# Will this change to a Trainium2 kernel pass its check?

The kernel runs 3 model parts in a row (switch, bloom560, glmedge) on the 8 cores of one Trainium2 chip. It is written with Tile and Bass and kept as a source tree under src/, which a build step joins into one file. The check builds it, runs it in the instruction-level simulator with the race detector on, and compares the outputs with a reference. The source before the change passes.

## The change

~~~diff
--- a/src/common/exchange.py
+++ b/src/common/exchange.py
@@ -2,32 +2,38 @@
 from concourse.replica_groups import get_cc_xor_peer_info
 from src.common.arena import BF
 from src.common.kernel import CORES
-def exchange(k, parts, **pattern):
-    sent = k.nc.gpsimd.remote_dma_broadcast_local_sem_inc * len(parts)
-    with k.tc.collective(replica_groups=CORES, shared_outs=[out for out, _ in parts], sems=len(parts) + 1) as cc:
+def exchange(k, parts, then=None, moves=(), **pattern):
+    n, sent = len(parts), k.nc.gpsimd.remote_dma_broadcast_local_sem_inc * len(parts)
+    outs = [out for out, _ in parts] + [every for _, every, _ in moves]
+    with k.tc.collective(replica_groups=CORES, shared_outs=outs, sems=n + 1 + len(moves)) as cc:
         for (out, in_), sem in zip(parts, cc.sems):
-            inc = cc.remote_dma_broadcast_einops(out, in_, remote_sem=sem, local_sem=cc.sems[-1], **pattern)
+            inc = cc.remote_dma_broadcast_einops(out, in_, remote_sem=sem, local_sem=cc.sems[n], **pattern)
             cc.wait_inc(sem, inc, acquire=[out])
-        cc.wait_inc(cc.sems[-1], sent, acquire_for_writing=[in_ for _, in_ in parts], block_collective=True)
+        cc.wait_inc(cc.sems[n], sent, acquire_for_writing=[in_ for _, in_ in parts], block_collective=True)
+        if then:
+            then()
+            send_to_rank0(k, cc, moves, cc.sems[n + 1 :])
 def on_rank0(k, work):
     for arm in k.tc.SwitchCoreId([mybir.EngineType.SP], n=128):
         if arm.logical % 8 == 0:
             work()
 def to_rank0(k, moves):
-    tc = k.tc
-    with tc.collective(replica_groups=CORES, shared_outs=[every for _, every, _ in moves], sems=len(moves), stream=moves[0][0].tensor.name) as cc:
-        for arm in tc.SwitchCoreId([mybir.EngineType.Pool], n=128):
-            rank = arm.logical % 8
-            if rank:
-                peer = get_cc_xor_peer_info(arm.logical, rank, node_id_4=arm.node_id_4)
-                route = dict(pid=peer.peer_pid, routing_id=peer.peer_routing_id, dma_engine_mask=peer.peer_dma_mask)
-                for (part, _, place), sem in zip(moves, cc.sems):
-                    cc.remote_dma(place(rank), part, remote_sem=sem, **route)
-                continue
+    with k.tc.collective(replica_groups=CORES, shared_outs=[every for _, every, _ in moves], sems=len(moves), stream=moves[0][0].tensor.name) as cc:
+        send_to_rank0(k, cc, moves, cc.sems, barrier=True)
+def send_to_rank0(k, cc, moves, sems, barrier=False):
+    for arm in k.tc.SwitchCoreId([mybir.EngineType.Pool], n=128):
+        rank = arm.logical % 8
+        if rank:
+            peer = get_cc_xor_peer_info(arm.logical, rank, node_id_4=arm.node_id_4)
+            route = dict(pid=peer.peer_pid, routing_id=peer.peer_routing_id, dma_engine_mask=peer.peer_dma_mask)
+            for (part, _, place), sem in zip(moves, sems):
+                cc.remote_dma(place(rank), part, remote_sem=sem, **route)
+            continue
+        if barrier:
             cc.wait_entry_barrier(synchronizes=[])
-            masks = [get_cc_xor_peer_info(arm.logical ^ r, r, node_id_4=arm.node_id_4).peer_dma_mask for r in range(1, 8)]
-            for (_, every, _), sem in zip(moves, cc.sems):
-                cc.wait_inc(sem, sum(mask.bit_count() for mask in masks), acquire=[every])
+        masks = [get_cc_xor_peer_info(arm.logical ^ r, r, node_id_4=arm.node_id_4).peer_dma_mask for r in range(1, 8)]
+        for (_, every, _), sem in zip(moves, sems):
+            cc.wait_inc(sem, sum(mask.bit_count() for mask in masks), acquire=[every])
 class Rows:
     def __init__(self, k, tile, out):
         self.k, self.tile = k, tile
@@ -47,9 +53,9 @@
     def own(self):
         for tile, _, cols in self.tiles:
             self.k.nc.scalar.dma_start(out=self.out[0:16, cols], in_=tile[0:16, :])
-    def send(self):
+    def moves(self):
         place = lambda every: lambda rank: every[16 * rank : 16 * rank + 16, :]
-        to_rank0(self.k, [(tile[0:16, :], every[:, :], place(every)) for tile, every, _ in self.tiles])
+        return [(tile[0:16, :], every[:, :], place(every)) for tile, every, _ in self.tiles]
     def store(self):
         for _, every, cols in self.tiles:
             self.k.nc.sync.dma_start(out=self.out[16:, cols], in_=every[16:, :])
--- a/src/common/stream.py
+++ b/src/common/stream.py
@@ -1,4 +1,4 @@
-RING = 16
+RING = 8
 class Stream:
     def __init__(self, tc):
         self.queue = tc.nc.sync
--- a/src/glmedge/front.py
+++ b/src/glmedge/front.py
@@ -17,17 +17,18 @@
     one = dve(v.tensor_copy(a.y1b[:, lo:mid], a.ps[:, lo:mid]))
     finished(k, dve, "y1b")
     dve.wait(v, one)
-    first = dve(mean_square(nc, v, a.junk3[:], a.y1b[:, lo:mid], R, a.r3[:, 0:1]))
+    dve.wait(v, dve(mean_square(nc, v, a.junk3[:], a.y1b[:, lo:mid], R, a.r3[:, 0:1])))
+    first = dve(v.tensor_scalar(a.r3[:, 0:1], a.r3[:, 0:1], EPS, None, op0=ALU.add))
     beside()
-    dve.wait(v, first)
     pe.wait(s, done[1])
-    act.wait(v, act(mean_square(nc, s, a.gate3[:, 0:512], a.ps[:, mid:hi], R, a.r3[:, 1:2])))
-    total = dve(v.tensor_scalar(a.r3[:, 0:1], a.r3[:, 0:1], a.r3[:, 1:2], EPS, op0=ALU.add, op1=ALU.add))
+    squared = act(mean_square(nc, s, a.gate3[:, 0:512], a.ps[:, mid:hi], R, a.r3[:, 1:2]))
+    act.wait(v, squared)
     two = dve(v.tensor_copy(a.y1b[:, mid:hi], a.ps[:, mid:hi]))
     finished(k, dve, "y1b")
-    dve.wait(s, total)
-    act.wait(s, act(s.activation(a.r3[:, 0:1], a.r3[:, 0:1], ACTF.Ln)))
-    rstd = act(s.activation(a.r3[:, 0:1], a.r3[:, 0:1], ACTF.Exp, scale=-0.5))
+    act.wait(s, squared)
+    dve.wait(s, first)
+    act.wait(s, act(s.activation(a.r3[:, 1:2], a.r3[:, 1:2], ACTF.Ln, bias=a.r3[:, 0:1])))
+    rstd = act(s.activation(a.r3[:, 0:1], a.r3[:, 1:2], ACTF.Exp, scale=-0.5))
     dve.wait(v, two)
     return rstd
 def scale(k, rstd):
--- a/src/schedule.py
+++ b/src/schedule.py
@@ -30,9 +30,7 @@
         y1.send()
         glm.feed(k)
         on_rank0(k, lambda: (y1.own(), y1.store()))
-        exchange(k, [(a.parts3_0[:], a.part3_0[:]), (a.parts3_1[:], a.part3_1[:])], rearrange="R (S j) f -> S (R j) f", sizes=dict(j=16))
-        glm.finish(k)
-        y2.own()
-        y2.send()
+        parts = [(a.parts3_0[:], a.part3_0[:]), (a.parts3_1[:], a.part3_1[:])]
+        exchange(k, parts, lambda: (glm.finish(k), y2.own()), y2.moves(), rearrange="R (S j) f -> S (R j) f", sizes=dict(j=16))
         on_rank0(k, y2.store)
 
--- a/src/switch/outproj.py
+++ b/src/switch/outproj.py
@@ -21,10 +21,13 @@
     for i, (lo, hi) in enumerate(WIDE):
         pe.wait(s, ticks[i])
         squared = act(mean_square(nc, s, a.junk_s[:, lo:hi], a.ps[:, lo:hi], D, a.rr[:, i : i + 1]))
-    act.wait(v, squared)
-    dve.wait(s, dve(v.tensor_scalar(a.rr[:, 0:1], a.rr[:, 0:1], a.rr[:, 1:2], EPS, op0=ALU.add, op1=ALU.add)))
-    act.wait(s, act(s.activation(a.rr[:, 0:1], a.rr[:, 0:1], ACTF.Ln)))
-    rstd = act(s.activation(a.rr[:, 0:1], a.rr[:, 0:1], ACTF.Exp, scale=-0.5))
+        if i == 0:
+            act.wait(v, squared)
+            first = dve(v.tensor_scalar(a.rr[:, 0:1], a.rr[:, 0:1], EPS, None, op0=ALU.add))
+    act.wait(s, squared)
+    dve.wait(s, first)
+    act.wait(s, act(s.activation(a.rr[:, 1:2], a.rr[:, 1:2], ACTF.Ln, bias=a.rr[:, 0:1])))
+    rstd = act(s.activation(a.rr[:, 0:1], a.rr[:, 1:2], ACTF.Exp, scale=-0.5))
     warm(k, 6, 6)
     act.wait(v, rstd)
     act.wait(s, rstd)
@@ -37,5 +40,4 @@
             rows = a.ps[:, 1024 * (h + 1) + lo : 1024 * (h + 1) + hi]
             pe.wait(eng, pe(nc.tensor.matmul(rows, a.sel[:, h, :], a.h1[:, lo:hi], start=True, stop=True)))
             c(copy(a.sent[:, h, lo:hi], rows))
-    warm(k, 6, 9)
 
--- a/src/switch/route.py
+++ b/src/switch/route.py
@@ -9,6 +9,7 @@
     st.load(a.gown, a.gown[:], src(g, k.pid_sp * 256, (2048, 4), (8, 32), (1, 8)))
 def masks(k):
     nc, a, v, dve, ps = k.nc, k.a, k.nc.vector, k.dve, k.a.bank(7)
+    warm(k, 6, 1)
     v.tensor_copy(a.gownf[:], a.gown[:])
     v.tensor_scalar(a.mall[:], a.gall[:], 0.0, None, op0=ALU.not_equal)
     dve.wait(v, dve(v.tensor_scalar(a.counti[:, 1:2], a.counti[:, 0:1], 2, 7, op0=ALU.logical_shift_right, op1=ALU.bitwise_and)))
@@ -18,7 +19,6 @@
     v.tensor_copy(a.mine[:, 0:1], a.sums[:, bass.ds(k.pid, 1)])
     dve.wait(v, dve(v.tensor_scalar(a.owner[:], a.count[:, 0:8].unsqueeze(2).broadcast_to([128, 8, 16]), a.core[:], None, op0=ALU.is_equal)))
     dve.wait(nc.tensor, dve(v.tensor_tensor(a.split[:], a.owner[:, :, 0:8], a.sums[:].unsqueeze(1).broadcast_to([128, 8, 8]), op=ALU.mult)))
-    warm(k, 6, 2)
     nc.tensor.matmul(ps[:, 0:8], a.below[:], a.mown[:], start=True, stop=True)
     nc.tensor.matmul(ps[:, 16:17], a.owner[:].rearrange("p d j -> p (d j)"), a.mine[:, 0:1], start=True, stop=True)
     k.pe.wait(v, k.pe(nc.tensor.matmul(ps[0:1, 64:128], a.ones[:, 0:1], a.split[:].rearrange("p r c -> p (r c)"), start=True, stop=True)))
--- a/src/switch/sections.py
+++ b/src/switch/sections.py
@@ -109,15 +109,16 @@
         outproj.begin(k)
         touch(k, pe="wo1", act="sent", dve="h1", bank=6, spare=5)
         warm(k, 6, 2)
-        ticks = outproj.project(k)
-        outproj.select(k, ticks)
+        constants.build_rows(k)
+        route.gated(k)
+        k.dve(k.nc.vector.tensor_copy(a.gm1f[:], a.gm1[:]))
+        ready = route.receiver(k)
+        outproj.select(k, outproj.project(k))
         finished(k, k.act, "sent")
         finished(k, k.dve, "sent")
         resume(k)
-        constants.build_rows(k)
-        route.gated(k)
-        k.dve(k.nc.vector.tensor_copy(a.gm1f[:], a.gm1[:]))
-        route.turn(k, route.receiver(k))
+        route.turn(k, ready)
+        warm(k, 6, 8)
 def expert(k):
     nc, a = k.nc, k.a
     with section(
@@ -127,8 +128,8 @@
         dve="ps gm1f hc relu1 hid1 eo back alibi2 slope2 ga2 gx2 gm2 bm2 ga2f gx2f gm2f bm2f wqkv2 wext2",
         pool="hid1 alibi2",
     ):
-        touch(k, pe="compact", act="hc relu1", dve="hid1")
-        warm(k, 5, 5)
+        touch(k, pe="compact", act="hc relu1", dve="hid1", spare=5)
+        warm(k, 6, 5)
         tail = k.pool(nc.gpsimd.memset(a.hid1[:, :, experts.SLOTS :], 0.0))
         got_down = load.load_expert(k, "down")
         bloom_load.load_out_projection(k, (1,))
~~~

## Review

The change merges the last exchange and the move to rank 0 into one collective, halves RING, and reorders the routing and output projection code. The diff hunk for src/switch/sections.py begins near line 109. This reading is to find out which tiles are opened by each section of src/switch/sections.py around dispatch and expert, and where route and constants calls stand before the change.

~~~text
$ cat -n src/switch/sections.py | sed -n '1,80p'
1	from src.bloom560 import load as bloom_load
2	from src.bloom560 import prepare
3	from src.common import columns, constants
4	from src.common.norm import LN_EXP
5	from src.common.order import finished, section
6	from src.common.stream import landed, rest, resume
7	from src.common.warm import touch, warm
8	from src.switch import attention, experts, front, load, outproj, qkv, route
9	def attend(k):
10	    nc, a = k.nc, k.a
11	    with section(
12	        k, "switch_attention",
13	        pe="ps ident zeros x1all h1t w_raw qa1 qb1 k1 p1 pt1 v1 nat1 flip",
14	        act="ps x1all junk_s r1 ga1f h1t qf1 k1 v1 s1 negm1 p1 pt1 mix1",
15	        dve="ps ga1 ga1f x1all junk_v r1 h1t side sides k1 qf1 qa1 qb1 bias_a bias_b s1 negm1 pt1 rec1 nat1 mix1",
16	        pool=constants.ALL + " gx2 bx2 wext2 v1 mix1",
17	    ):
18	        nc.scalar.preload_act_table_set(LN_EXP)
19	        k.find_half()
20	        first = constants.begin(k)
21	        k.pool.wait(nc.tensor, first)
22	        warm(k, 3, 10)
23	        got_x = front.load_x(k, 0) | front.load_x(k, 1)
24	        got_c = columns.direct(k, a.ga1, "switch_g_a", 6)
25	        got_x |= front.load_x(k, 2)
26	        got_w = qkv.load_w(k, (qkv.K,))
27	        got_x |= front.load_x(k, 3)
28	        got_w |= qkv.load_w(k, (qkv.Q, qkv.V))
29	        x = front.Tokens(k, got_x)
30	        sides = constants.sides(k, first)
31	        for i in range(4):
32	            x.square(i)
33	            if i % 2:
34	                x.rstd(i // 2)
35	        nc.vector.wait_ge(*got_c)
36	        gain = k.dve(nc.vector.tensor_copy(a.ga1f[:], a.ga1[:]))
37	        k.dve.wait(nc.scalar, gain)
38	        for i in range(4):
39	            x.scale(i)
40	            if i % 2:
41	                x.turn(i // 2)
42	        k.find_index()
43	        got_b = load.load_bias(k)
44	        load.load_out_projection(k)
45	        load.load_own_tokens(k)
46	        route.load_gates(k)
47	        columns.direct(k, a.gm1, "switch_g_m", 6)
48	        load.load_expert(k, "gate")
49	        load.load_expert(k, "up")
50	        x.square(4)
51	        k.dve.wait(nc.vector, gain)
52	        x.out(0, 1)
53	        x.square(5)
54	        x.rstd(2)
55	        x.out(0, 0)
56	        x.out(0, 2)
57	        landed(nc.tensor, got_w[qkv.K])
58	        first_k = qkv.project(k, qkv.K, 0, x)
59	        landed(nc.tensor, got_w[qkv.Q])
60	        first_q = qkv.project(k, qkv.Q, 0, x)
61	        x.square(6)
62	        x.square(7)
63	        x.rstd(3)
64	        for i in range(4, 8):
65	            x.scale(i)
66	            if i % 2:
67	                x.turn(i // 2)
68	        k.dve.wait(nc.gpsimd, k.dve.n)
69	        ones = k.pool(nc.gpsimd.memset(a.v1[:, :, :, 64:65], 1.0))
70	        late = constants.build(k)
71	        zeros = k.pool(nc.gpsimd.memset(a.mix1[:], 0.0))
72	        bloom_load.load_qkv(k, prepare.zero(k))
73	        bloom_load.load_vectors(k)
74	        columns.load_turned(k)
75	        bloom_load.load_up(k, (0,))
76	        keys = [qkv.keys(k, 0, first_k, on_act=True)]
77	        for b in range(3):
78	            x.out(1, b)
79	        landed(nc.tensor, got_w[qkv.V])
80	        keys[0][0].wait(nc.tensor, keys[0][1])
~~~

This reading is to find out how dispatch and expert in src/switch/sections.py open their tiles and calls.

~~~text
$ cat -n src/switch/sections.py | sed -n '81,160p'
81	        qkv.project_v(k, 0, x, range(2))
82	        second_k = qkv.project(k, qkv.K, 1, x)
83	        queries = qkv.queries(k, 0, first_q, on_act=True)
84	        k.dve.wait(nc.vector, sides)
85	        own = qkv.own(k, 0, queries)
86	        first_v = qkv.project_v(k, 0, x, range(2, 4))
87	        keys.append(qkv.keys(k, 1, second_k, on_act=True))
88	        first_v = qkv.values(k, 0, first_v, ones)
89	        for ticket in got_b:
90	            nc.vector.wait_ge(*ticket)
91	        k.pool.wait(nc.vector, zeros)
92	        k.pool.wait(nc.scalar, zeros)
93	        k.pool.wait(nc.tensor, late)
94	        attention.Attention(k, x, ones, {0: [*keys, (k.dve, own)], 1: [(k.act, first_v)]}).run()
95	def dispatch(k):
96	    a = k.a
97	    with section(
98	        k, "switch_dispatch",
99	        pe="ps ident selg compact xo got1 wo1 sel h1 zeros below mown owner mine ones split blocks nrowb",
100	        act="ps zeros junk_s rr h1",
101	        dve="ps gown gownf mown rank sel pos16 selg gall mall sums mine core owner split nrow nrowb cnt ncmax row16 same16 counti gm1 gm1f val compact count comb expand h1 rr",
102	    ):
103	        rest(k, "mix1")
104	        bloom_load.load_up(k, (1,))
105	        bloom_load.load_out_projection(k, (0,))
106	        route.masks(k)
107	        route.sender(k)
108	        finished(k, k.dve, "flag")
109	        outproj.begin(k)
110	        touch(k, pe="wo1", act="sent", dve="h1", bank=6, spare=5)
111	        warm(k, 6, 2)
112	        ticks = outproj.project(k)
113	        outproj.select(k, ticks)
114	        finished(k, k.act, "sent")
115	        finished(k, k.dve, "sent")
116	        resume(k)
117	        constants.build_rows(k)
118	        route.gated(k)
119	        k.dve(k.nc.vector.tensor_copy(a.gm1f[:], a.gm1[:]))
120	        route.turn(k, route.receiver(k))
121	def expert(k):
122	    nc, a = k.nc, k.a
123	    with section(
124	        k, "switch_experts",
125	        pe="ps sent_in compact hc w_e_gate w_e_up hid1 w_e_down expand eo zeros",
126	        act="ps zeros gm1f hc relu1 eo back wraw2 ga2f wqkv2",
127	        dve="ps gm1f hc relu1 hid1 eo back alibi2 slope2 ga2 gx2 gm2 bm2 ga2f gx2f gm2f bm2f wqkv2 wext2",
128	        pool="hid1 alibi2",
129	    ):
130	        touch(k, pe="compact", act="hc relu1", dve="hid1")
131	        warm(k, 5, 5)
132	        tail = k.pool(nc.gpsimd.memset(a.hid1[:, :, experts.SLOTS :], 0.0))
133	        got_down = load.load_expert(k, "down")
134	        bloom_load.load_out_projection(k, (1,))
135	        bloom_load.load_up(k, (3, 4, 5, 6))
136	        ready = experts.compaction(k)
137	        aside = prepare.alongside(k)
138	        hid = experts.gate_up(k, ready, aside)
139	        for _ in aside:
140	            pass
141	        experts.expand(k, hid, experts.down(k, hid, tail, got_down))
~~~

The diff also halves RING in src/common/stream.py from 16 to 8. This reading is to find out how RING is used there to assign semaphores and what resume, rest and landed do.

~~~text
$ cat -n src/common/stream.py | sed -n '1,70p'
1	RING = 16
2	class Stream:
3	    def __init__(self, tc):
4	        self.queue = tc.nc.sync
5	        self.ring = [tc.alloc_semaphore(f"load{i}") for i in range(RING)]
6	        self.next, self.counts, self.done = 0, [0] * RING, {}
7	    def reset(self):
8	        self.counts, self.done = [0] * RING, {}
9	    def load(self, tensor, out, in_):
10	        i = self.next
11	        self.next = (i + 1) % RING
12	        sem = self.ring[i]
13	        if self.counts[i]:
14	            self.queue.wait_ge(sem, self.counts[i])
15	        self.queue.dma_start(out=out, in_=in_).then_inc(sem, 16)
16	        self.counts[i] += 16
17	        self.done.setdefault((sem, self.counts[i]), []).append(tensor[:])
18	        return sem, self.counts[i]
19	def landed(engine, *tickets):
20	    for sem, count in tickets:
21	        engine.wait_ge(sem, count)
22	def rest(k, name):
23	    k.stream.load(getattr(k.a, name), k.a.first_column(name)[0:1, :], k.ins["bloom560_b_o"][0:1].unsqueeze(0))
24	def resume(k):
25	    k.act.wait(k.stream.queue, k.act.n)
26	    k.dve.wait(k.stream.queue, k.dve.n)
~~~

Within a section, stream reuse waits on its own earlier load, and dispatch keeps ps, selg, compact and row16 among its tiles. Open hazards: shared bytes under y2all, bank 6 warms, r3 and rr waits, ring clearing. What do section, finished and the waits in src/common/order.py do?

~~~text
$ cat -n src/common/order.py | sed -n '1,80p'
1	from contextlib import contextmanager
2	class Counter:
3	    def __init__(self, tc, name, engine):
4	        self.sem, self.engine, self.n = tc.alloc_semaphore(name), engine, 0
5	        self.seen = {}
6	    def __call__(self, ins, by=1):
7	        ins.then_inc(self.sem, by)
8	        self.n += by
9	        return self.n
10	    def wait(self, engine, tick):
11	        if tick > self.seen.get(engine, 0):
12	            engine.wait_ge(self.sem, tick)
13	            self.seen[engine] = tick
14	    def reset(self):
15	        self.n, self.seen = 0, {}
16	def finished(k, counter, *names):
17	    k.early.setdefault((counter.sem, counter.n), []).extend(getattr(k.a, x)[:] for x in names)
18	@contextmanager
19	def section(k, name, **uses):
20	    counters = dict(pe=k.pe, act=k.act, dve=k.dve, pool=k.pool)
21	    for c in counters.values():
22	        c.reset()
23	    k.stream.reset()
24	    k.early, done = {}, {}
25	    with k.tc.tile_critical(name=name, done=done):
26	        yield
27	        for which, names in uses.items():
28	            c = counters[which]
29	            assert c.n, (name, which)
30	            done.setdefault((c.sem, c.n), []).extend(getattr(k.a, x)[:] for x in names.split())
31	        for key, tensors in (*k.early.items(), *k.stream.done.items()):
32	            done.setdefault(key, []).extend(tensors)
~~~

The change moves warm calls among banks 5 and 6 and adds spare=5 to a touch. What do touch and warm in src/common/warm.py write, and which tile or bank do they use?

~~~text
$ cat -n src/common/warm.py | sed -n '1,60p'
1	from src.common.kernel import ACTF
2	def warm(k, bank, n):
3	    out = k.a.bank(bank) if isinstance(bank, int) else bank
4	    for _ in range(n):
5	        k.nc.tensor.matmul(out, k.a.zeros[:, 0:128], k.a.zeros[:], start=True, stop=True)
6	def touch(k, pe="", act="", dve="", bank=7, spare=6):
7	    nc, column = k.nc, k.a.first_column
8	    for name in pe.split():
9	        nc.tensor.matmul(k.a.bank(bank)[0:1, 0:1], column(name), k.a.zeros[:, 0:1], start=True, stop=True)
10	    for names, eng, c, row in ((act, nc.scalar, k.act, 0), (dve, nc.vector, k.dve, 32)):
11	        cells = [column(name) for name in names.split()] + [k.a.bank(spare)[row : row + 1, 0:1]]
12	        for cell in cells:
13	            rows = slice(0, 128) if cell.shape[0] == 128 else slice(row, row + 1)
14	            last = eng.activation(cell, k.a.zeros[rows, 0:1], ACTF.Copy) if eng is nc.scalar else eng.memset(cell, 0.0)
15	        c.wait(eng, c(last))
16	    return k.dve.n
~~~

Touch writes one cell of the spare bank from ScalarE (row 0) and another from VectorE (row 32), and warm overwrites a whole bank from PE. The changed expert swaps banks 5 and 6 between them. Which banks do compaction, gate_up, down and expand in src/switch/experts.py use, and after which waits?

~~~text
$ cat -n src/switch/experts.py | sed -n '1,80p'
1	from src.common.kernel import ACTF, ALU, chain
2	from src.switch.config import FT, KT, SLOTS
3	from src.switch.outproj import WIDE
4	def compaction(k):
5	    nc, a, pe = k.nc, k.a, k.pe
6	    ticks = []
7	    for bank, tiles in ((2, (0, 1)), (3, (2, 3)), (4, (4,)), (7, (5,))):
8	        outs = {t: a.bank(bank)[:, 256 * (t % 2) : 256 * (t % 2) + SLOTS] for t in tiles}
9	        for t in tiles:
10	            last = chain(nc, outs[t], ((a.sent_in[:, h, t::KT], a.compact[:, h, 0:SLOTS]) for h in range(2)))
11	        on_act = bank in (2, 4)
12	        eng, c = (nc.scalar, k.act) if on_act else (nc.vector, k.dve)
13	        pe.wait(eng, pe(last))
14	        for t in tiles:
15	            scale = a.gm1f[:, t : t + 1]
16	            ins = nc.scalar.activation(a.hc[:, t, :], outs[t], ACTF.Copy, scale=scale) if on_act else nc.vector.tensor_scalar_mul(a.hc[:, t, :], outs[t], scale)
17	            ticks.append((c, c(ins)))
18	    return ticks
19	def gate_up(k, ready, aside):
20	    nc, a, pe, dve, v, s = k.nc, k.a, k.pe, k.dve, k.nc.vector, k.nc.scalar
21	    ticks = []
22	    def arriving():
23	        for t, (c, tick) in enumerate(ready):
24	            c.wait(nc.tensor, tick)
25	            yield a.w_e_gate[:, t, 0::FT], a.hc[:, t, :]
26	    for m in range(FT):
27	        out, cols = a.bank((5, 6, 4, 7)[m % 4]), slice(m, None, FT)
28	        if m >= 4:
29	            dve.wait(nc.tensor, ticks[m - 4])
30	        if m:
31	            chain(nc, out[:, 0:SLOTS], ((a.w_e_gate[:, t, cols], a.hc[:, t, :]) for t in range(KT)))
32	        else:
33	            for t, (w, x) in enumerate(arriving()):
34	                nc.tensor.matmul(out[:, 0:SLOTS], w, x, start=t == 0, stop=t == KT - 1)
35	        tick = pe(chain(nc, out[:, 256 : 256 + SLOTS], ((a.w_e_up[:, t, cols], a.hc[:, t, :]) for t in range(KT))))
36	        pe.wait(s, tick)
37	        if m >= 2:
38	            dve.wait(s, ticks[m - 2])
39	        k.act.wait(v, k.act(s.activation(a.relu1[:, m % 2, :], out[:, 0:SLOTS], ACTF.Relu)))
40	        ticks.append(dve(v.tensor_tensor(a.hid1[:, m, 0:SLOTS], a.relu1[:, m % 2, :], out[:, 256 : 256 + SLOTS], op=ALU.mult)))
41	        next(aside, None)
42	    return ticks
43	def down(k, hid, zeros, got):
44	    nc, a, pe = k.nc, k.a, k.pe
45	    k.pool.wait(nc.tensor, zeros)
46	    done = []
47	    for (lo, hi), low, high in zip(WIDE, (2, 3), (4, 7)):
48	        first, second = a.bank(low)[:, 0 : hi - lo], a.bank(high)[:, 0 : hi - lo]
49	        for m in range(FT):
50	            k.dve.wait(nc.tensor, hid[m])
51	            if lo == 0 and m % 4 == 0:
52	                nc.tensor.wait_ge(*got[m // 4])
53	            last = nc.tensor.matmul(first, a.hid1[:, m, 0:128], a.w_e_down[:, m, lo:hi], start=m == 0, stop=m == FT - 1)
54	        pe.wait(nc.scalar, pe(last))
55	        done.append((k.act, k.act(nc.scalar.copy(a.eo[:, 0, lo:hi], first))))
56	        for m in range(FT):
57	            part = second[64 * (m % 2) : 64 * (m % 2) + 64, :]
58	            last = nc.tensor.matmul(part, a.hid1[:, m, 128:192], a.w_e_down[:, m, lo:hi], start=m < 2, stop=m >= FT - 2)
59	        pe.wait(nc.vector, pe(last))
60	        done.append((k.dve, k.dve(nc.vector.tensor_copy(a.eo[:, 1, lo:hi], second))))
61	    return done
62	def expand(k, hid, done):
63	    nc, a, pe, dve = k.nc, k.a, k.pe, k.dve
64	    dve.wait(nc.tensor, hid[FT - 1])
65	    for (lo, hi), ready, banks in zip(WIDE, (done[:2], done[2:]), ((5, 6), (3, 3))):
66	        for c, tick in ready:
67	            c.wait(nc.tensor, tick)
68	        for h in range(2):
69	            out = a.bank(banks[h])[:, (hi - lo) * h * (lo > 0) : (hi - lo) * (h * (lo > 0) + 1)]
70	            last = chain(nc, out, ((a.expand[:, s, h, :], a.eo[:, s, lo:hi]) for s in range(2)))
71	            if lo == 0:
72	                eng, c, copy = (nc.vector, dve, nc.vector.tensor_copy) if h else (nc.scalar, k.act, nc.scalar.copy)
73	                pe.wait(eng, pe(last))
74	                c(copy(a.back[:, h, lo:hi], out))
75	        if lo:
76	            pe.wait(nc.scalar, pe(last))
77	            k.act(nc.scalar.copy(a.back[:, :, lo:hi], a.bank(3).rearrange("p (h f) -> p h f", h=2)))
~~~

Lines 26 to 34 of experts.py put the m=0 result in bank 5, and t=0 and t=1 wait on ScalarE ticks, so the VectorE touch cell of the new spare bank 5 may race. Does prepare.alongside run code before gate_up, and does any line make PE wait on VectorE before m=0?

~~~text
$ cat -n src/bloom560/prepare.py | sed -n '1,60p'
1	from src.bloom560.config import BIG, KIN
2	from src.common import columns
3	from src.common.arena import BF
4	from src.common.kernel import ACTF, ALU
5	def zero(k):
6	    a, g = k.a, k.nc.gpsimd
7	    for tile in (a.gx2, a.bx2):
8	        g.memset(tile[:], 0.0)
9	    return k.pool(g.memset(a.wext2[:, :, 4:6, :], 0.0))
10	def pad(k):
11	    a, v = k.a, k.nc.vector
12	    k.act.wait(v, k.act.n)
13	    v.memset(a.qa2[64:128, :], 0.0)
14	    v.memset(a.qb2[0:64, :], 0.0)
15	    k.dve(v.memset(a.v2[:, :, :, 64:65], 1.0))
16	def alongside(k):
17	    a, g, v, s, pool, dve, act = k.a, k.nc.gpsimd, k.nc.vector, k.nc.scalar, k.pool, k.dve, k.act
18	    ints = a.alibi2[:, 1, :].bitcast(a.counti.dtype)
19	    pool.wait(v, pool(g.iota(ints, pattern=[[1, 1024]], base=-896, channel_multiplier=-1)))
20	    dve.wait(v, dve(v.tensor_scalar_mul(a.alibi2[:, 0, :], ints, a.slope2[:, 0:1])))
21	    yield
22	    scaled = dve(v.tensor_scalar_mul(a.alibi2[:, 1, :], ints, a.slope2[:, 1:2]))
23	    yield
24	    dve.wait(g, scaled)
25	    for h in range(2):
26	        out = a.alibi2[:, h, :]
27	        last = g.affine_select(out=out, in_=out, pattern=[[-1, 1024]], compare_op=ALU.is_ge, fill=-BIG, base=896, channel_multiplier=1)
28	    pool(last)
29	    for f, b in ((a.ga2f, a.ga2), (a.gx2f, a.gx2), (a.gm2f, a.gm2)):
30	        v.tensor_copy(f[:], b[:])
31	    cast = dve(v.tensor_copy(a.bm2f[:], a.bm2[:]))
32	    dve.wait(s, cast)
33	    dve.wait(v, cast)
34	    scaled = None
35	    for t in range(KIN + 1):
36	        if scaled is not None:
37	            act.wait(v, scaled)
38	            out = a.wqkv2[0:43, t - 1, :, :]
39	            dve(v.scalar_tensor_tensor(out, a.wext2[0:43, :, t - 1, :], a.gx2f[0:43, t - 1 : t], out, op0=ALU.mult, op1=ALU.add))
40	        if t < KIN:
41	            scaled = act(s.activation(a.wqkv2[:, t, :, :], a.wraw2[:, :, t, :], ACTF.Copy, scale=a.ga2f[:, t : t + 1]))
42	        yield
43	def biases(k):
44	    nc, a, v, pe, dve = k.nc, k.a, k.nc.vector, k.pe, k.dve
45	    pe.wait(v, pe(columns.turn(k, a.bank(7))))
46	    cols = dve(v.tensor_copy(a.cols[:], a.bank(7).bitcast(BF)[:, 0 : columns.NT]))
47	    dve.wait(nc.tensor, cols)
48	    pad(k)
49	    for m in range(3):
50	        out = a.bank(7)[:, m : m + 1]
51	        for t in range(KIN):
52	            nc.tensor.matmul(out, a.wraw2[:, m, t, :], a.ba2[:, t : t + 1], start=t == 0, stop=False)
53	        for t in range(KIN):
54	            last = nc.tensor.matmul(out, a.wext2[0:43, m, t, :], a.bx2[0:43, t : t + 1], start=False, stop=t == KIN - 1)
55	    pe.wait(v, pe(last))
56	    dve.wait(v, cols)
57	    at = columns.AT["bloom560_b_q"]
58	    dve.wait(v, dve(v.tensor_tensor(a.bias2[:, 0:3], a.bank(7)[:, 0:3], a.cols[:, at : at + 3], op=ALU.add)))
59	    return dve(v.tensor_scalar(a.bias2[:, 3:4], a.bias2[:, 0:1], 0.125, None, op0=ALU.mult))
~~~

Alongside is a generator whose first line runs only at next(aside) on line 41 of experts.py, so it adds no PE wait before m=0. The y2all placement remains open: where do y2all and the tiles of glm.finish lie in the plan of src/glmedge?

~~~text
$ grep -rnE 'stack\(|y2|parts3|part3|r3\b|a\.z4\b|def finish|junk3|gate3' src/glmedge
src/glmedge/sections.py:8:        act="ps zeros gate3 part3_1 x4",
src/glmedge/sections.py:9:        dve="ps gate3 hid3 part3_1",
src/glmedge/sections.py:12:        touched = touch(k, pe="w3g own3 y1b", act="x4 gate3", dve="part3_0", spare=4)
src/glmedge/sections.py:19:def finish(k):
src/glmedge/sections.py:20:    with section(k, "glm_sum", pe="ps same16 parts3_0 parts3_1 zeros", act="ps zeros y2_1", dve="ps y2_1"):
src/glmedge/sections.py:21:        touch(k, pe="same16", dve="y2_0", spare=4)
src/glmedge/sections.py:24:        finished(k, k.act, "y2_0")
src/glmedge/sections.py:25:        finished(k, k.dve, "y2_0")
src/glmedge/mlp.py:54:                gate = act(s.activation(a.gate3[:, lo:hi], a.bank(3 + first // 4)[:, 0 : hi - lo], ACTF.Silu))
src/glmedge/mlp.py:57:                ticks.append(dve(v.tensor_tensor(hid[:, lo:hi], a.gate3[:, lo:hi], a.bank(5 + first // 4)[:, 0 : hi - lo], op=ALU.mult)))
src/glmedge/mlp.py:71:        c(copy((a.part3_1 if n // 2 else a.part3_0)[:, 512 * (n % 2) : 512 * (n % 2) + 512], a.bank(BANKS[n])))
src/glmedge/mlp.py:73:            finished(k, k.act, "part3_0")
src/glmedge/mlp.py:74:            finished(k, k.dve, "part3_0")
src/glmedge/mlp.py:77:    parts, y2 = ((a.parts3_0, a.y2_0), (a.parts3_1, a.y2_1))[half]
src/glmedge/mlp.py:83:        c(copy(y2[0:16, cols], out))
src/glmedge/front.py:20:    first = dve(mean_square(nc, v, a.junk3[:], a.y1b[:, lo:mid], R, a.r3[:, 0:1]))
src/glmedge/front.py:24:    act.wait(v, act(mean_square(nc, s, a.gate3[:, 0:512], a.ps[:, mid:hi], R, a.r3[:, 1:2])))
src/glmedge/front.py:25:    total = dve(v.tensor_scalar(a.r3[:, 0:1], a.r3[:, 0:1], a.r3[:, 1:2], EPS, op0=ALU.add, op1=ALU.add))
src/glmedge/front.py:29:    act.wait(s, act(s.activation(a.r3[:, 0:1], a.r3[:, 0:1], ACTF.Ln)))
src/glmedge/front.py:30:    rstd = act(s.activation(a.r3[:, 0:1], a.r3[:, 0:1], ACTF.Exp, scale=-0.5))
src/glmedge/front.py:35:    k.dve(k.nc.vector.tensor_scalar_mul(k.a.z4[0:32, :], k.a.y1b[0:32, :], k.a.r3[0:32, 0:1]))
src/glmedge/plan.py:3:    **stack(WO2, ("w3g", [2, 8, 768], BF), ("w3u", [2, 8, 768], BF), end=A0 + 22_016),
src/glmedge/plan.py:4:    **stack(WU2, ("wd3", [6, 2048], BF)),
src/glmedge/plan.py:5:    **stack(A0 + 22_016, ("part3_0", [1024], BF), ("part3_1", [1024], BF), ("parts3_0", [1024], BF), ("parts3_1", [1024], BF)),
src/glmedge/plan.py:6:    **stack(A0 + 22_016, ("z4", [1024], BF)),
src/glmedge/plan.py:7:    **stack(WU2 + 24_576, ("y2all_0", [1024], BF), ("y2all_1", [1024], BF), ("y2_0", [1024], BF), ("y2_1", [1024], BF)),
src/glmedge/plan.py:8:    **stack(A0 + 30_208, ("hid3", [6, 128], BF), ("gate3", [768], F32), ("x4", [8, 128], BF), ("junk3", [512], BF), end=A0 + 38_400),
src/glmedge/plan.py:9:    **stack(A0 + 45_088, ("x4n", [1024], BF)),
src/glmedge/plan.py:10:    **stack(
src/glmedge/plan.py:12:        ("own3", [128], BF), ("r3", [2], F32), ("g3", [2, 8], BF), ("g3f", [2, 8], F32),
src/glmedge/plan.py:15:    **stack(A0 + 48_160, ("strip3", [240], BF)),
~~~

Plan lines 4, 5 and 7 put y2all_0 behind wd3, apart from part3, parts3 and y2, so glm.finish shares no bytes with y2all. Do the Tile docs say who orders accesses of different engines inside tile_critical?

~~~text
$ grep -rnE tile_critical docs/trainium-docs/programming-models/02-tile.md
(library or docs, not printed)
~~~

The grep in 02-tile.md answered: line 118 says the section body is raw and gets no waits from Tile between its instructions. Does entry or exit with done synchronise the engines in a way that could order the touch memset before PE?

~~~text
$ cat -n docs/trainium-docs/programming-models/02-tile.md | sed -n '116,160p'
(library or docs, not printed)
~~~

Whether chain in src/common/kernel.py hides a wait between engines is not yet shown. Does chain issue matmuls only, and how are the counters made?

~~~text
$ cat -n src/common/kernel.py | sed -n '1,60p'
1	import concourse.bass as bass
2	from concourse import mybir
3	from src.common.order import Counter
4	from src.common.stream import Stream
5	ALU, ACTF, AX = mybir.AluOpType, mybir.ActivationFunctionType, mybir.AxisListType
6	CORES = [list(range(8))]
7	class Kernel:
8	    def __init__(self, tc, ins, outs, arena):
9	        self.tc, self.nc, self.ins, self.outs, self.a = tc, tc.nc, ins, outs, arena
10	        nc = self.nc
11	        self.stream = Stream(tc)
12	        self.pool, self.pe = Counter(tc, "pool", nc.gpsimd), Counter(tc, "pe", nc.tensor)
13	        self.act, self.dve = Counter(tc, "act", nc.scalar), Counter(tc, "dve", nc.vector)
14	        self.pid = nc.vector.partition_id()
15	        self.half = self.pid % 2
16	        self.half_t = nc.tensor.partition_id() % 2
17	    def find_half(self):
18	        self.half_s = self.nc.scalar.partition_id() % 2
19	    def find_index(self):
20	        self.pid_sp = self.nc.sync.partition_id()
21	        self.half_sp = self.pid_sp % 2
22	def src(ap, offset, *dims):
23	    return bass.AP(ap, offset, [list(d) for d in dims])
24	def chain(nc, out, pairs):
25	    pairs = list(pairs)
26	    for i, (lhsT, rhs) in enumerate(pairs):
27	        last = nc.tensor.matmul(out, lhsT, rhs, start=i == 0, stop=i == len(pairs) - 1)
28	    return last
~~~

kernel.py lines 24 to 28 showed chain has no wait. Bank 5 therefore stays unguarded at m=0. What does the check report?

## Verdict

1. The change merges the last exchange with the y2 sends, halves RING, splits EPS sums, moves routing earlier, and in expert moves the touch spare cell from bank 6 to bank 5 and warm from bank 5 to 6.
2. Collective: glmedge/plan.py lines 4, 5, 7 keep y2all apart from parts3 and y2.
3. RING: stream.py 13-14 waits for the earlier load on each reuse within a section; its cross-section count is likely safe.
4. rr and r3: every new in-place step has a wait on its producer in the diff.
5. Weightiest: touch (warm.py 10-15) has VectorE memset row 32 of bank 5. gate_up m=0 (experts.py 27, 32-34) writes all rows of bank 5. Its t=0 and t=1 wait on ScalarE ticks (bank 2, experts.py 7, 11-17); the first VectorE tick comes at t=2. ScalarE waits on PE there, not VectorE. alongside is lazy and chain has no wait. Tile adds none between the instructions of a section's body. Before, bank 6 held the cell, and m=1 came after t=2's VectorE wait; warm used bank 5 without touch. The PE write at t=0 is now unordered with the memset: a race.

Forecast: data race.

## The check

~~~text
tile_stack_switch_bloom560_glmedge.py: 40 modules, 1762 lines
E   concourse.bass_interp.WorkerRaceCondition: Worker process crashed during simulation: 1 (exit code 1), 2 (exit code 1), 3 (exit code 1), 4 (exit code 1), 5 (exit code 1), 6 (exit code 1), 7 (exit code 1), 8 (exit code 1)
E   Worker 1 raised bass_rust.PsumBankConflict: PSUM bank conflict (core 0): PE WRITE(ps) and the earlier DVE WRITE(ps) both use PSUM bank 5, partitions 32-63, and nothing orders them: the earlier instruction is DVE instruction #118 and engine PE is only synchronized with DVE instructions through #116. Two engines may not access one 2048-byte PSUM bank within the same 32-partition quadrant at the same time, reads included and whether or not their bytes overlap (here partitions 32-32 on DVE and 0-127 on PE): the bank is one single-ported RAM per partition and the hardware does not arbitrate. On trn2 the NEFF runs to completion and NRT reports TRAINIUM_NC_ERROR_TYPE_PSUM_COLLISION (NRT_EXEC_COMPLETED_WITH_ERR, code 1004), a colliding read can return corrupted data and a colliding Activation or DVE write is mostly dropped; measured for every pairing of a PE write, an Activation read or write and a DVE read or write in one block, clean across quadrants and across banks. Order the two with a semaphore wait, or put them on different banks. (neuron-cc's scheduler fences such pairs, in a pas
E   Prior Instruction I-1286 : DVE Memset wait:S[DMAHOSTGEN0_88]>=16 out=[dt.float32@ps_set+133632:[[4096, 1], [1, 1]]] mode=Const constant=0  update:S[dve]++1 layer=timed_kernel
E   Current Instruction I-1325 :  PE Matmult wait:S[load2]>=48 out=[dt.float32@ps_set+2560:[[4096, 128], [1, 176]]] in=[dt.bfloat16@timed_kernel/hc_141_set:[[1056, 128], [1, 176]], dt.bfloat16@timed_kernel/w_e_gate_110_set:[[9216, 128], [12, 128]]] start_tensor_calc=True stop_tensor_calc=False tile_size=(128, 128) tile_position=(0, 0)  layer=timed_kernel
E   Prior WRITE AP: PhysicalAccessPattern(ap=[[4096, 1], [1, 1]], offset=133632, dtype=dt.float32, dynamic_ap_info=None, memref='ps', memsetref='ps_set', shape_register=None, bass_ap=None)
E   Current WRITE AP: PhysicalAccessPattern(ap=[[4096, 128], [1, 176]], offset=2560, dtype=dt.float32, dynamic_ap_info=None, memref='ps', memsetref='ps_set', shape_register=None, bass_ap=None)
E   Prior Instruction Traceback:
E     File "test_sim_stack_switch_bloom560_glmedge.py", line 1161, in test_tile_stack_switch_bloom560_glmedge
E       _rtest()
E     File "test_sim_stack_switch_bloom560_glmedge.py", line 867, in test_tile_stack_switch_bloom560_glmedge
E       _ret = tile_stack_switch_bloom560_glmedge_kernel(tc, ins, outs)
E     File "src/main.py:29, in tile_stack_switch_bloom560_glmedge_kernel
E       schedule__run(k)
E     File "src/schedule.py:17, in schedule__run
E       switch_sections__expert(k)
E     File "src/switch/sections.py:131, in switch_sections__expert
E       common_warm__touch(k, pe="compact", act="hc relu1", dve="hid1", spare=5)
E     File "src/common/warm.py:14, in common_warm__touch
E       last = eng.activation(cell, k.a.zeros[rows, 0:1], common_kernel__ACTF.Copy) if eng is nc.scalar else eng.memset(cell, 0.0)
E   Current Instruction Traceback:
E     File "test_sim_stack_switch_bloom560_glmedge.py", line 1161, in test_tile_stack_switch_bloom560_glmedge
E       _rtest()
E     File "test_sim_stack_switch_bloom560_glmedge.py", line 867, in test_tile_stack_switch_bloom560_glmedge
E       _ret = tile_stack_switch_bloom560_glmedge_kernel(tc, ins, outs)
E     File "src/main.py:29, in tile_stack_switch_bloom560_glmedge_kernel
E       schedule__run(k)
E     File "src/schedule.py:17, in schedule__run
E       switch_sections__expert(k)
E     File "src/switch/sections.py:139, in switch_sections__expert
E       hid = switch_experts__gate_up(k, ready, aside)
E     File "src/switch/experts.py:34, in switch_experts__gate_up
E       nc.tensor.matmul(out[:, 0:switch_config__SLOTS], w, x, start=t == 0, stop=t == switch_config__KT - 1)
E   (The other workers' errors are in this exception's `raised`, and on stderr.)
1 failed
~~~

## Finding the cause

The check reported a data race: the PE matmul of experts.py line 34 against the VectorE memset of the touch at sections.py line 131, both in bank 5, partitions 32 to 63. Does check.log name any other conflict on another worker?

~~~text
$ grep -rnE 'Worker [0-9]+ raised|only synchronized with' check.log
446:E   Worker 1 raised bass_rust.PsumBankConflict: PSUM bank conflict (core 0): PE WRITE(ps) and the earlier DVE WRITE(ps) both use PSUM bank 5, partitions 32-63, and nothing orders them: the earlier instruction is DVE instruction #118 and engine PE is only synchronized with DVE instructions through #116. Two engines
~~~

The question on other workers stands with the grep of check.log. The dispatch section now ends with a warm call behind route.turn, and expert touches bank 5. What do the changed lines of sections.py say, and which tick is the last that PE gives in dispatch?

~~~text
$ cat -n src/switch/sections.py | sed -n '95,144p'
95	def dispatch(k):
96	    a = k.a
97	    with section(
98	        k, "switch_dispatch",
99	        pe="ps ident selg compact xo got1 wo1 sel h1 zeros below mown owner mine ones split blocks nrowb",
100	        act="ps zeros junk_s rr h1",
101	        dve="ps gown gownf mown rank sel pos16 selg gall mall sums mine core owner split nrow nrowb cnt ncmax row16 same16 counti gm1 gm1f val compact count comb expand h1 rr",
102	    ):
103	        rest(k, "mix1")
104	        bloom_load.load_up(k, (1,))
105	        bloom_load.load_out_projection(k, (0,))
106	        route.masks(k)
107	        route.sender(k)
108	        finished(k, k.dve, "flag")
109	        outproj.begin(k)
110	        touch(k, pe="wo1", act="sent", dve="h1", bank=6, spare=5)
111	        warm(k, 6, 2)
112	        constants.build_rows(k)
113	        route.gated(k)
114	        k.dve(k.nc.vector.tensor_copy(a.gm1f[:], a.gm1[:]))
115	        ready = route.receiver(k)
116	        outproj.select(k, outproj.project(k))
117	        finished(k, k.act, "sent")
118	        finished(k, k.dve, "sent")
119	        resume(k)
120	        route.turn(k, ready)
121	        warm(k, 6, 8)
122	def expert(k):
123	    nc, a = k.nc, k.a
124	    with section(
125	        k, "switch_experts",
126	        pe="ps sent_in compact hc w_e_gate w_e_up hid1 w_e_down expand eo zeros",
127	        act="ps zeros gm1f hc relu1 eo back wraw2 ga2f wqkv2",
128	        dve="ps gm1f hc relu1 hid1 eo back alibi2 slope2 ga2 gx2 gm2 bm2 ga2f gx2f gm2f bm2f wqkv2 wext2",
129	        pool="hid1 alibi2",
130	    ):
131	        touch(k, pe="compact", act="hc relu1", dve="hid1", spare=5)
132	        warm(k, 6, 5)
133	        tail = k.pool(nc.gpsimd.memset(a.hid1[:, :, experts.SLOTS :], 0.0))
134	        got_down = load.load_expert(k, "down")
135	        bloom_load.load_out_projection(k, (1,))
136	        bloom_load.load_up(k, (3, 4, 5, 6))
137	        ready = experts.compaction(k)
138	        aside = prepare.alongside(k)
139	        hid = experts.gate_up(k, ready, aside)
140	        for _ in aside:
141	            pass
142	        experts.expand(k, hid, experts.down(k, hid, tail, got_down))
~~~

Touch returns k.dve.n at warm.py line 16, and src/glmedge/sections.py line 12 keeps that value as touched. Which wait does glm place with it, and on which engine?

~~~text
$ cat -n src/glmedge/sections.py | sed -n '1,30p'
1	from src.common.order import finished, section
2	from src.common.warm import touch, warm
3	from src.glmedge import mlp
4	def feed(k):
5	    with section(
6	        k, "glm_mlp",
7	        pe="ps w3g w3u x4n x4 own3 y1b hid3 wd3 zeros ident",
8	        act="ps zeros gate3 part3_1 x4",
9	        dve="ps gate3 hid3 part3_1",
10	    ):
11	        k.nc.scalar.preload_act_table_set("silu_and_others")
12	        touched = touch(k, pe="w3g own3 y1b", act="x4 gate3", dve="part3_0", spare=4)
13	        mlp.residual(k)
14	        warm(k, 3, 5)
15	        turned = mlp.turn(k)
16	        k.pe.wait(k.nc.sync, k.pe.n)
17	        warm(k, 3, 3)
18	        mlp.down(k, mlp.gate_up(k, turned, touched))
19	def finish(k):
20	    with section(k, "glm_sum", pe="ps same16 parts3_0 parts3_1 zeros", act="ps zeros y2_1", dve="ps y2_1"):
21	        touch(k, pe="same16", dve="y2_0", spare=4)
22	        warm(k, 3, 2)
23	        mlp.add_up(k, 0)
24	        finished(k, k.act, "y2_0")
25	        finished(k, k.dve, "y2_0")
26	        mlp.add_up(k, 1)
~~~

The printed line names the bank 5 conflict for worker 1 (core 0), and glm.feed hands touched to mlp.gate_up; no wait on touched was shown in those lines. Does a PE wait on the expert touch value, placed after compaction, clear the check?

The message names the PE matmul at experts.py line 34 and the VectorE memset from warm.py line 14, called at sections.py line 131, both in bank 5, partitions 32 to 63. The change gave that touch spare=5, so the memset writes row 32 of bank 5. gate_up puts m=0 in bank 5, and its t=0 matmul writes partitions 0 to 127 after a ScalarE tick; the first VectorE tick comes at t=2. PE was synchronized with VectorE through #116, while the memset is #118. The old default bank 6 was first used by gate_up at m=1, after that tick. Going back to bank 6 would likely conflict with the warm matmuls at sections.py lines 121 and 132, so PE should wait for the touch value instead.

~~~diff
--- a/src/switch/sections.py
+++ b/src/switch/sections.py
@@ -128,13 +128,14 @@
         dve="ps gm1f hc relu1 hid1 eo back alibi2 slope2 ga2 gx2 gm2 bm2 ga2f gx2f gm2f bm2f wqkv2 wext2",
         pool="hid1 alibi2",
     ):
-        touch(k, pe="compact", act="hc relu1", dve="hid1", spare=5)
+        touched = touch(k, pe="compact", act="hc relu1", dve="hid1", spare=5)
         warm(k, 6, 5)
         tail = k.pool(nc.gpsimd.memset(a.hid1[:, :, experts.SLOTS :], 0.0))
         got_down = load.load_expert(k, "down")
         bloom_load.load_out_projection(k, (1,))
         bloom_load.load_up(k, (3, 4, 5, 6))
         ready = experts.compaction(k)
+        k.dve.wait(nc.tensor, touched)
         aside = prepare.alongside(k)
         hid = experts.gate_up(k, ready, aside)
         for _ in aside:
~~~

The bank 5 conflict goes away, because PE waits for the last VectorE tick of the touch before gate_up. The wait adds no cycle, since the touch precedes the VectorE work that waits for PE in this section. The check likely passes, with the merged collective as the remaining uncertainty.

~~~text
tile_stack_switch_bloom560_glmedge.py: 40 modules, 1763 lines
Relative error of output 0 in the simulator: 4.139e-03
Relative error of output 1 in the simulator: 6.875e-03
Relative error of output 2 in the simulator: 7.987e-03
1 passed
~~~

The fix was run again with one part left out at a time (lines of the changed kernel):
- src/switch/sections.py:131: needed; without it: E   NameError: name 'touched' is not defined
- src/switch/sections.py:138: needed; without it: E   concourse.bass_interp.WorkerRaceCondition: Worker process crashed during simulation: 1 (exit code 1), 2 (exit code 1), 3 (exit code 1), 4 (exit code 1), 5 (exit code 1), 6 (exit code 1), 7 (exit c

## Why

The change gave expert's touch (src/switch/sections.py line 131) spare=5, so its VectorE memset (src/common/warm.py line 14) writes row 32 of bank 5. In src/switch/experts.py gate_up puts m=0 in bank 5; its t=0 matmul (line 34) waits for a ScalarE tick from compaction, and a VectorE tick is first waited for at t=2. The check raised PsumBankConflict: the memset was DVE instruction #118, PE was synchronized only through #116. With k.dve.wait(nc.tensor, touched) at line 138 the check passed; without it a WorkerRaceCondition came back, its printed text cut short. In these runs expert's touch cell failed in bank 5, where gate_up's first write had no VectorE tick of the section behind it, and held with that wait; before the change it held in bank 6, which gate_up wrote only after such a tick.

Read before the verdict: src/switch/sections.py:1-80, src/switch/sections.py:81-160, src/common/stream.py:1-70, src/common/order.py:1-80, src/common/warm.py:1-60, src/switch/experts.py:1-80, src/bloom560/prepare.py:1-60, docs/trainium-docs/programming-models/02-tile.md:116-160, src/common/kernel.py:1-60.
